# Will this change to a Trainium2 kernel pass its check?

The kernel runs 3 model parts in a row (internlm, longf, tinymoe) on the 8 cores of one Trainium2 chip. It is written with Tile and Bass and kept as a source tree under src/, which a build step joins into one file. The check builds it, runs it in the instruction-level simulator with the race detector on, and compares the outputs with a reference. The source before the change passes.

## The change

~~~diff
--- a/src/internlm/attend.py
+++ b/src/internlm/attend.py
@@ -37,7 +37,7 @@
     softmax.turned(k, u, where(k, u)[2], where(k, u)[4], k.nc.scalar)
 def mix_pe(k, u):
     i = ORDER[u // GROUP]
-    free = [(k.s.ve, i + 1), (k.s.me, u) if u else (k.s.gp, 3)]
+    free = [(k.s.ve, i + 1), *([(k.s.me, u)] if u else [])]
     softmax.mix_pe(k, u, k.bank[7][:, 0:128], [k.t.v[:, j] for j in range(i + 1)], free)
 def mixed_dve(k, u):
     i, g = ORDER[u // GROUP], u % GROUP
--- a/src/internlm/output.py
+++ b/src/internlm/output.py
@@ -2,20 +2,18 @@
 from src.internlm.config import BLOCKS, CHUNKS, FIRST, MIX0_IN, MIX_IN, OWN, UNITS, block
 def next_bank(k, b):
     return k.bank[5 + b][:, 0:128]
-def next_pe(k, j, free):
+def next_pe(k, j, b, free):
     pe, t, s = k.nc.tensor, k.t, k.s
-    k.stream.wait(pe, "xo", "wo_next", "wo_rest")
-    for b in range(2):
-        pe.wait_ge(*free[b])
-        pe.matmul(next_bank(k, b), block(t.xo[:, j], b), t.ident, start=True, stop=False, skip_group_check=True)
-    pe.wait_ge(getattr(s, f"x1t{j}"), MIX_IN)
-    for b in range(2):
-        accumulate(pe, next_bank(k, b), ((block(t.wo[:, c], b), t.mixT[:, j, c // 2, c % 2]) for c in range(CHUNKS)), new=False).then_inc(s.ob, 1)
-def next_dve(k, j, n):
-    dve, s = k.nc.vector, k.s
-    for b in range(2):
-        dve.wait_ge(s.ob, 2 * n + b + 1)
-        dve.tensor_copy(k.t.yT[:, j, b], next_bank(k, b)).then_inc(s.yb0, 1)
+    if j == b == 0:
+        k.stream.wait(pe, "xo", "wo_next", "wo_rest")
+    pe.wait_ge(*free)
+    pe.matmul(next_bank(k, b), block(t.xo[:, j], b), t.ident, start=True, stop=False, skip_group_check=True)
+    if b == 0:
+        pe.wait_ge(getattr(s, f"x1t{j}"), MIX_IN)
+    accumulate(pe, next_bank(k, b), ((block(t.wo[:, c], b), t.mixT[:, j, c // 2, c % 2]) for c in range(CHUNKS)), new=False).then_inc(s.ob, 1)
+def next_dve(k, j, b):
+    k.nc.vector.wait_ge(k.s.ob, 2 * j + b + 1)
+    k.nc.vector.tensor_copy(k.t.yT[:, j, b], next_bank(k, b)).then_inc(k.s.yb0, 1)
 def rest_block(k, b):
     return k.bank[1][:, 256 * (b - 2) : 256 * (b - 1)]
 def rest_begin_pe(k):
--- a/src/internlm/plan.py
+++ b/src/internlm/plan.py
@@ -32,10 +32,11 @@
         if h == 0:
             load("x1", rows_of_x(k, 1))
     load("wq", half(t.wq, "w_q", 0), half(t.wq, "w_q", 1))
+    load("x2", rows_of_x(k, 2))
+    by_tile = lambda n: ins["internlm_" + n].rearrange("(i p) e -> p i e", p=128)
+    load("turn", (t.cs[:, 0], by_tile("cos")), (t.cs[:, 1], by_tile("sin")))
 def load_more(k):
-    by_tile = lambda n: k.ins["internlm_" + n].rearrange("(i p) e -> p i e", p=128)
-    k.stream.load("turn", (k.t.cs[:, 0], by_tile("cos")), (k.t.cs[:, 1], by_tile("sin")))
-    for i in range(2, TILES):
+    for i in range(3, TILES):
         k.stream.load(f"x{i}", rows_of_x(k, i))
 def load_output(k):
     t, x, w = k.t, k.ins["internlm_x"], k.ins["internlm_w_o"].rearrange("(c p) n -> p c n", p=128)
--- a/src/longf/attend.py
+++ b/src/longf/attend.py
@@ -31,7 +31,7 @@
     return k.bank[7 - 4 * (u % 2)][0:64, 0:128]
 def mix_pe(k, u):
     t, h, n = where(u)
-    free = [(k.s.me, max(u - 1, FIRST_UNIT))]
+    free = [(k.s.gp, 3)] if u == FIRST_UNIT else [(k.s.me, max(u - 1, FIRST_UNIT))]
     softmax.mix_pe(k, u, mix_bank(k, u), [k.t.vv[:, j, 64 * h : 64 * h + 64] for j in range(n // 128)], free)
 def mixed_dve(k, u):
     t, h, n = where(u)
--- a/src/longf/handover.py
+++ b/src/longf/handover.py
@@ -2,16 +2,16 @@
 from src.common.routes import IDS, order, rank
 from src.internlm.config import tile_of
 from src.longf.config import HALO, LOCAL_TILE, LOCAL_TOKEN, MATES, PARTS, X_IN, X_OUT
-def block(k, arm, j, b, n):
+def block(k, arm, j, b):
     g, t, s, me = k.nc.gpsimd, k.t, k.s, rank(arm)
-    g.wait_ge(s.yb0, n + 1)
+    g.wait_ge(s.yb0, 2 * j + b + 1)
     l, m, lo = LOCAL_TILE[me // MATES][tile_of(me // MATES, j)], me % MATES, 64 * (me % 2)
     part = (t.lx[lo : lo + 64, l, 4 + m // 2], t.yT[0:64, j, b], lo) if b else (t.lx[:, l, m], t.yT[:, j, b], 0)
     send_all(g, arm, {peer: [part] for peer in order(me)[::2]}, getattr(s, f"x2r{l}{b}"), s.x2s)
-def halo(k, arm):
+def halo(k, arm, n):
     g, t, s, me = k.nc.gpsimd, k.t, k.s, rank(arm)
-    g.wait_ge(s.ld, 1)
-    g.wait_ge(s.la, 1)
+    g.wait_ge(s.ld, n)
+    g.wait_ge(s.la, n)
     inner = [(t.kk[:, 0, 256:384], t.kk[:, 0, 128:256], 0), (t.kk[0:64, 1, 256:384], t.kk[0:64, 1, 128:256], 0), (t.vv[:, 2], t.vv[:, 1], 0)]
     send_all(g, arm, {me ^ 4: inner}, s.x2h, s.x2hs)
 def own(k, arm):
--- a/src/longf/plan.py
+++ b/src/longf/plan.py
@@ -17,21 +17,21 @@
 LOCAL = "lk lq ld la xl wj lo st pr rs ct xb xf xt xv up ge dn dc dd zz yb".split()
 REMOTE = [*(f"x2r{l}{b}" for l in range(2) for b in range(2)), "x2h", *(f"x{n}{r}" for n in ("3r", "4b") for r in range(4)), "x4r", "y1r"]
 SENT = ["x2s", "x2hs", "x3s", "x4s", "x4bs", "y1s"]
-def load_heads(k):
+def heads(k):
+    loads = []
     for dst, n in ((k.t.wk2, "w_k"), (k.t.wq2, "w_q"), (k.t.wv2, "w_v")):
         rows = k.ins["longf_" + n].rearrange("(m r) n -> r m n", r=QUARTER)
-        ends = [(dst[64 * a : 64 * a + 64, 4:6], rows[128:QUARTER, a::2]) for a in range(2)]
-        k.stream.load("heads_" + n, (dst[:, 0:4], rows[0:128]), *ends)
+        parts = [(dst[:, 0:4], rows[0:128]), *((dst[64 * a : 64 * a + 64, 4:6], rows[128:QUARTER, a::2]) for a in range(2))]
+        loads += [(j, *part) for j, part in zip(k.stream.book("heads_" + n, len(parts)), parts)]
+    return loads
+def load_small(k):
+    row = lambda n, lo, hi: k.ins["longf_" + n][lo:hi].unsqueeze(0)
     parts = ((B_V, "b_v", 0, 192), (B_Q, "b_q", 0, 192), (B_K, "b_k", 0, 128), (B_3 + 64, "b_k", 128, 192))
-    k.stream.load("biases", *((k.t.rows[64:65, at : at + hi - lo], k.ins["longf_" + n][lo:hi].unsqueeze(0)) for at, n, lo, hi in parts))
-def load_small(k):
-    t, ins = k.t, k.ins
-    row = lambda n, lo, hi: ins["longf_" + n][lo:hi].unsqueeze(0)
-    half = lambda n, h: row(n, HALF * h, HALF * h + HALF).to_broadcast([64, HALF])
-    k.stream.load("bo", (t.rows[0:1, 768:1536], row("b_o", 0, 768)))
-    k.stream.load("vec", *((t.vec[64 * h : 64 * h + 64, j], half(n, h)) for j, n in enumerate(("g_a", "b_a", "g_m", "b_m")) for h in range(2)))
-    k.stream.load("bup", (t.rows[0:1, 0:768], row("b_up", 0, 768)))
-    k.stream.load("bdown", (t.rows[32:33, 0:768], row("b_down", 0, 768)))
+    k.stream.load("biases", *((k.t.rows[64:65, at : at + hi - lo], row(n, lo, hi)) for at, n, lo, hi in parts))
+    for name, n, part, at in (("bo", "b_o", 0, 768), ("bup", "b_up", 0, 0), ("bdown", "b_down", 32, 0)):
+        k.stream.load(name, (k.t.rows[part : part + 1, at : at + 768], row(n, 0, 768)))
+    both = lambda n: k.ins["longf_" + n].rearrange("(h n) -> h n", h=2).unsqueeze(1).to_broadcast([2, 64, HALF])
+    k.stream.load("vec", *((k.t.vec[:, j], both(n)) for j, n in enumerate(("g_a", "b_a", "g_m", "b_m"))))
 def load_rows(k, name, dst, source):
     src = k.ins["longf_" + source].rearrange("(c p) n -> p c n", p=128)
     k.stream.load(name, *((dst[:, c], src[:, c]) for c in range(6)), cut=SHORT)
--- a/src/longf/project.py
+++ b/src/longf/project.py
@@ -1,15 +1,14 @@
 from src.common.matmul import accumulate
 from src.common.types import ACT, ALU
 from src.longf.config import B_3, B_K, B_Q, B_V, CHUNKS, PARTS, SCALE, X_IN
-ORDER = (1, 0)
 KBANK, QBANK = (5, 2), (6, 3)
 def join_pool(k):
     g, t = k.nc.gpsimd, k.t
     k.stream.wait(g, "heads_w_q", "heads_w_k")
     for n, w in enumerate((t.wq2, t.wk2)):
         g.tensor_copy(t.w3[:, :, 64 * n : 64 * n + 64], w[:, :, 128:192]).then_inc(k.s.wj, 1)
-def pe(k, n, free):
-    pe, t, s, l = k.nc.tensor, k.t, k.s, ORDER[n]
+def pe(k, n, l, free):
+    pe, t, s = k.nc.tensor, k.t, k.s
     if n == 0:
         k.stream.wait(pe, "heads_w_k", "heads_w_q", "heads_w_v", "biases")
         pe.wait_ge(s.wj, 2)
@@ -29,15 +28,15 @@
     last.then_inc(s.lk, 1)
     accumulate(pe, qacc[:, 0:128], ((t.wq2[:, c, 0:128], x[c]) for c in range(CHUNKS)), new=False)
     accumulate(pe, qacc[:, 128:320], ((x[c], t.wv2[:, c]) for c in range(CHUNKS)), new=False).then_inc(s.lq, 1)
-def dve(k, n):
-    dve, t, l, acc = k.nc.vector, k.t, ORDER[n], k.bank[KBANK[n]]
+def dve(k, n, l):
+    dve, t, acc = k.nc.vector, k.t, k.bank[KBANK[n]]
     here = slice(128 * l, 128 * l + 128)
     dve.wait_ge(k.s.lk, n + 1)
     dve.tensor_copy(t.kk[:, 0, here], acc[:, 0:128])
     dve.tensor_copy(t.kk[0:64, 1, here], acc[64:128, 128:256])
     dve.tensor_scalar(t.q[0:64, 1, here], acc[0:64, 128:256], SCALE, None, ALU.mult).then_inc(k.s.ld, 1)
-def act(k, n):
-    a, t, l, acc = k.nc.scalar, k.t, ORDER[n], k.bank[QBANK[n]]
+def act(k, n, l):
+    a, t, acc = k.nc.scalar, k.t, k.bank[QBANK[n]]
     a.wait_ge(k.s.lq, n + 1)
     a.activation(t.q[:, 0, 128 * l : 128 * l + 128], acc[:, 0:128], ACT.Copy, scale=SCALE)
     a.copy(t.vv[:, l], acc[:, 128:320]).then_inc(k.s.la, 1)
--- a/src/order/attention.py
+++ b/src/order/attention.py
@@ -12,13 +12,16 @@
         (first if rank(arm) < MATES else second)(k)
 def sp(k):
     plan.load(k)
-    mplan.load_small(k)
+    k.here = k.nc.sync.partition_id() == 0
     plan.load_more(k)
     plan.load_output(k)
-    k.here = k.nc.sync.partition_id() == 0
-    lplan.load_heads(k)
     plan.load_rest(k)
-    mplan.load_pieces(k, 0, 2)
+    heads_left = lplan.heads(k)
+    for n in range(6):
+        mplan.load_parts(k, 0, n, n + 1)
+        for part in heads_left[3 * n // 2 : 3 * (n + 1) // 2]:
+            k.stream.start(*part)
+    mplan.load_small(k)
     lplan.load_small(k)
 def pe(k):
     warm.ones_pe(k, 8, 6)
@@ -31,12 +34,10 @@
     project.pe(k, 0, 8, 16, ("wk", "wv"))
     project.pe(k, 1, 0, 16, ("wk", "wv"))
     project.pe(k, 0, 0, 16, ("wq",))
-    gates.pe(k)
     turn.pe(k, 2)
     project.pe(k, 1, 0, 16, ("wq",))
-    project.pe(k, 2, 0, 3)
+    project.pe(k, 2, 0, 8)
     heads.pe(k, 0)
-    project.pe(k, 2, 3, 8)
     turn.pe(k, 3)
     project.pe(k, 2, 8, 9)
     heads.pe(k, 1)
@@ -55,64 +56,67 @@
     project.pe(k, 3, 9, 12)
     attend.scores_pe(k, 2)
     attend.scores_pe(k, 3)
+    project.pe(k, 3, 12, 16)
     turn.pe(k, 4)
-    project.pe(k, 3, 12, 16)
-    project.pe(k, 4, 0, 4)
     attend.turn_pe(k, 2)
-    project.pe(k, 4, 4, 6)
+    project.pe(k, 4, 0, 2)
     attend.turn_pe(k, 3)
     attend.mix_pe(k, 2)
     heads.pe(k, 3)
+    project.pe(k, 4, 2, 6)
     attend.mix_pe(k, 3)
-    project.pe(k, 4, 6, 8)
     attend.scores_pe(k, 4)
     attend.scores_pe(k, 5)
-    project.pe(k, 4, 8, 10)
+    project.pe(k, 4, 6, 11)
     attend.scores_pe(k, 6)
     attend.scores_pe(k, 7)
-    project.pe(k, 4, 10, 12)
     attend.turn_pe(k, 4)
-    project.pe(k, 4, 12, 14)
+    project.pe(k, 4, 11, 14)
     attend.turn_pe(k, 5)
     attend.mix_pe(k, 4)
     project.pe(k, 4, 14, 16)
     attend.mix_pe(k, 5)
-    attend.turn_pe(k, 6)
-    attend.turn_pe(k, 7)
-    attend.mix_pe(k, 6)
-    attend.mix_pe(k, 7)
     by_half(k, k.nc.tensor, first_pe, second_pe)
 def first_pe(k):
     s = k.s
-    output.next_pe(k, 1, [(s.ex, 6), (s.ex, 6)])
-    heads.pe(k, 4)
-    output.next_pe(k, 0, [(s.yb0, 1), (s.yb0, 2)])
-    attend.scores_pe(k, 8)
-    attend.scores_pe(k, 9)
-    attend.turn_pe(k, 8)
-    lproject.pe(k, 0, (s.yb0, 4))
-    attend.mix_pe(k, 8)
-    attend.turn_pe(k, 9)
-    attend.mix_pe(k, 9)
-    lproject.pe(k, 1, (s.ex, 10))
-def second_pe(k):
-    s = k.s
+    for b in range(2):
+        output.next_pe(k, 0, b, (s.ex, 6))
+    for u in (6, 7):
+        attend.turn_pe(k, u)
+        attend.mix_pe(k, u)
     heads.pe(k, 4)
     attend.scores_pe(k, 8)
     attend.scores_pe(k, 9)
-    output.next_pe(k, 0, [(s.ex, 6), (s.ex, 6)])
+    for b in range(2):
+        output.next_pe(k, 1, b, (s.yb0, b + 1))
     attend.turn_pe(k, 8)
+    attend.mix_pe(k, 8)
     attend.turn_pe(k, 9)
+    lproject.pe(k, 0, 0, (s.yb0, 4))
+    attend.mix_pe(k, 9)
+    lproject.pe(k, 1, 1, (s.ex, 10))
+def second_pe(k):
+    s = k.s
+    for u in (6, 7):
+        attend.turn_pe(k, u)
+        attend.mix_pe(k, u)
+    heads.pe(k, 4)
+    attend.scores_pe(k, 8)
+    attend.scores_pe(k, 9)
+    output.next_pe(k, 0, 0, (s.ex, 6))
+    attend.turn_pe(k, 8)
     attend.mix_pe(k, 8)
+    output.next_pe(k, 0, 1, (s.ex, 6))
+    attend.turn_pe(k, 9)
     attend.mix_pe(k, 9)
-    lproject.pe(k, 0, (s.yb0, 2))
-    output.next_pe(k, 1, [(s.ld, 1), (s.la, 1)])
-    lproject.pe(k, 1, (s.ex, 10))
+    lproject.pe(k, 0, 1, (s.yb0, 2))
+    output.next_pe(k, 1, 0, (s.ld, 1))
+    output.next_pe(k, 1, 1, (s.la, 1))
+    lproject.pe(k, 1, 0, (s.ex, 10))
 def act(k):
     k.nc.scalar.preload_act_table_set("natural_log_exp_and_others")
     for i in range(3):
         norm.act(k, i)
-    gates.act(k)
     project.value_act(k, 0)
     norm.act(k, 3)
     heads.act(k, 0)
@@ -147,13 +151,17 @@
     attend.exp_act(k, 9)
     attend.turned_act(k, 8)
     attend.turned_act(k, 9)
-    for n in range(2):
-        lproject.act(k, n)
+    by_half(k, k.nc.scalar, first_act, second_act)
+def first_act(k):
+    lproject.act(k, 0, 0)
+    lproject.act(k, 1, 1)
+def second_act(k):
+    lproject.act(k, 0, 1)
+    lproject.act(k, 1, 0)
 def dve(k):
     for i in range(2):
         for b in range(2):
             turn.dve(k, i, b)
-    gates.diagonal_dve(k)
     project.products_dve(k, 0)
     turn.dve(k, 2, 0)
     turn.dve(k, 2, 1)
@@ -169,10 +177,10 @@
     attend.mixed_dve(k, 1)
     attend.max_dve(k, 2)
     attend.max_dve(k, 3)
-    turn.dve(k, 4, 0)
     project.products_dve(k, 3)
     project.sums(k, 3, 1, k.nc.vector)
     attend.weigh_dve(k, 2)
+    turn.dve(k, 4, 0)
     attend.weigh_dve(k, 3)
     turn.dve(k, 4, 1)
     attend.mixed_dve(k, 2)
@@ -189,57 +197,68 @@
     attend.mixed_dve(k, 5)
     project.products_dve(k, 4)
     project.sums(k, 4, 1, k.nc.vector)
+    by_half(k, k.nc.vector, first_dve, second_dve)
+def first_dve(k):
+    output.next_dve(k, 0, 0)
+    output.next_dve(k, 0, 1)
     attend.mixed_dve(k, 6)
     attend.mixed_dve(k, 7)
-    by_half(k, k.nc.vector, first_dve, second_dve)
-def first_dve(k):
+    attend.max_dve(k, 8)
+    attend.max_dve(k, 9)
     output.next_dve(k, 1, 0)
-    output.next_dve(k, 0, 1)
+    attend.weigh_dve(k, 8)
+    output.next_dve(k, 1, 1)
+    attend.weigh_dve(k, 9)
+    attend.mixed_dve(k, 8)
+    lproject.dve(k, 0, 0)
+    attend.mixed_dve(k, 9)
+    gates.diagonal_dve(k)
+    lproject.dve(k, 1, 1)
+def second_dve(k):
+    attend.mixed_dve(k, 6)
+    attend.mixed_dve(k, 7)
     attend.max_dve(k, 8)
     attend.max_dve(k, 9)
     attend.weigh_dve(k, 8)
-    attend.weigh_dve(k, 9)
-    lproject.dve(k, 0)
-    attend.mixed_dve(k, 8)
-    attend.mixed_dve(k, 9)
-    lproject.dve(k, 1)
-def second_dve(k):
-    attend.max_dve(k, 8)
-    attend.max_dve(k, 9)
     output.next_dve(k, 0, 0)
-    attend.weigh_dve(k, 8)
     attend.weigh_dve(k, 9)
     attend.mixed_dve(k, 8)
+    output.next_dve(k, 0, 1)
     attend.mixed_dve(k, 9)
-    lproject.dve(k, 0)
+    lproject.dve(k, 0, 1)
+    gates.diagonal_dve(k)
+    output.next_dve(k, 1, 0)
     output.next_dve(k, 1, 1)
-    lproject.dve(k, 1)
+    lproject.dve(k, 1, 0)
 def pool(k):
     consts.pool(k)
     for i in range(3):
         for half in range(2):
             project.sums(k, i, half, k.nc.gpsimd)
-    project.sums(k, 3, 0, k.nc.gpsimd)
-    lproject.join_pool(k)
     for arm in k.nc.gpsimd.switch_core_id(n=IDS):
-        for i in (1, 2, 3):
-            gather.tile(k, arm, i)
+        gather.tile(k, arm, 1)
+        project.sums(k, 3, 0, k.nc.gpsimd)
+        gather.tile(k, arm, 2)
+        gather.tile(k, arm, 3)
         project.sums(k, 4, 0, k.nc.gpsimd)
+        lproject.join_pool(k)
         (first_pool if rank(arm) < MATES else second_pool)(k, arm)
         handover.own(k, arm)
 def first_pool(k, arm):
-    for n, (j, b) in enumerate(((1, 0), (1, 1), (0, 0), (0, 1))):
-        handover.block(k, arm, j, b, n)
+    handover.block(k, arm, 0, 0)
+    handover.block(k, arm, 0, 1)
     gather.first(k, arm)
-    handover.halo(k, arm)
+    handover.block(k, arm, 1, 0)
+    handover.block(k, arm, 1, 1)
     gather.tile(k, arm, 4)
+    handover.halo(k, arm, 2)
 def second_pool(k, arm):
     gather.first(k, arm)
-    handover.block(k, arm, 0, 0, 0)
-    handover.block(k, arm, 0, 1, 1)
+    handover.block(k, arm, 0, 0)
+    handover.block(k, arm, 0, 1)
     gather.tile(k, arm, 4)
-    handover.halo(k, arm)
-    handover.block(k, arm, 1, 0, 2)
-    handover.block(k, arm, 1, 1, 3)
+    handover.halo(k, arm, 1)
+    handover.block(k, arm, 1, 0)
+    handover.block(k, arm, 1, 1)
 PROGRAMS = (consts.act, sp, pool, pe, act, dve)
 
--- a/src/order/longf.py
+++ b/src/order/longf.py
@@ -1,12 +1,14 @@
 from src.internlm import output as first
 from src.longf import attend, handover, plan, scatter
+from src.tinymoe import gates
 from src.tinymoe import plan as mplan
 def sp(k):
     handover.out_sp(k)
     plan.load_output(k)
     plan.load_up(k)
-    mplan.load_pieces(k, 2, 4)
+    mplan.load_pieces(k, 1, 4)
 def pe(k):
+    gates.pe(k)
     first.rest_begin_pe(k)
     for u in (10, 11, 12):
         attend.scores_pe(k, u)
@@ -34,6 +36,7 @@
     for step, u in zip("xxtxttxxtxtt", (10, 11, 10, 12, 11, 12, 13, 14, 13, 15, 14, 15)):
         (attend.exp_act if step == "x" else attend.turned_act)(k, u)
 def dve(k):
+    gates.dve(k)
     steps = {"m": attend.max_dve, "w": attend.weigh_dve, "o": attend.mixed_dve}
     for step, u in zip("mmwmwowoommwmwowoo", (10, 11, 10, 12, 11, 10, 12, 11, 12, 13, 14, 13, 15, 14, 13, 15, 14, 15)):
         steps[step](k, u)
--- a/src/tinymoe/gates.py
+++ b/src/tinymoe/gates.py
@@ -1,4 +1,5 @@
 from src.common.types import ALU
+from src.internlm.config import UNITS
 from src.tinymoe.config import EXPERTS, TOKENS
 def diagonal_dve(k):
     dve, t, gp = k.nc.vector, k.t, k.s.gp
@@ -12,9 +13,10 @@
 def pe(k):
     pe, t, s = k.nc.tensor, k.t, k.s
     pe.wait_ge(s.gp, 2)
+    pe.wait_ge(s.me, UNITS)
     pe.matmul(k.bank[7][:, 0 : EXPERTS * TOKENS], t.ones[0:TOKENS, :], t.diag.rearrange("t e u -> t (e u)"), start=True, stop=True).then_inc(s.gq, 1)
-def act(k):
-    a, t, s = k.nc.scalar, k.t, k.s
-    a.wait_ge(s.gq, 1)
-    a.copy(t.gb.rearrange("p e t -> p (e t)"), k.bank[7][:, 0 : EXPERTS * TOKENS]).then_inc(s.gp, 1)
+def dve(k):
+    dve, t, s = k.nc.vector, k.t, k.s
+    dve.wait_ge(s.gq, 1)
+    dve.tensor_copy(t.gb.rearrange("p e t -> p (e t)"), k.bank[7][:, 0 : EXPERTS * TOKENS]).then_inc(s.gp, 1)
 
~~~

## Review

The diff reorders every engine's program in src/order/attention.py, moving output.next_pe of j 0 ahead of the turns and mixes of units 6 and 7 on the first cores and gates.pe out of the file. This look asks what order the unchanged lines of that file give on the Tensor, Scalar and Vector engines around those hunks, above all for heads, mix, exp and mixed calls.

~~~text
$ cat -n src/order/attention.py | sed -n '105,184p'
105	    attend.turn_pe(k, 9)
106	    attend.mix_pe(k, 8)
107	    attend.mix_pe(k, 9)
108	    lproject.pe(k, 0, (s.yb0, 2))
109	    output.next_pe(k, 1, [(s.ld, 1), (s.la, 1)])
110	    lproject.pe(k, 1, (s.ex, 10))
111	def act(k):
112	    k.nc.scalar.preload_act_table_set("natural_log_exp_and_others")
113	    for i in range(3):
114	        norm.act(k, i)
115	    gates.act(k)
116	    project.value_act(k, 0)
117	    norm.act(k, 3)
118	    heads.act(k, 0)
119	    project.value_act(k, 1)
120	    norm.half_act(k, 0)
121	    heads.act(k, 1)
122	    norm.half_act(k, 1)
123	    attend.exp_act(k, 0)
124	    attend.exp_act(k, 1)
125	    norm.last_act(k)
126	    project.value_act(k, 2)
127	    attend.turned_act(k, 0)
128	    attend.turned_act(k, 1)
129	    heads.act(k, 2)
130	    attend.exp_act(k, 2)
131	    attend.exp_act(k, 3)
132	    project.value_act(k, 3)
133	    attend.turned_act(k, 2)
134	    attend.turned_act(k, 3)
135	    heads.act(k, 3)
136	    attend.exp_act(k, 4)
137	    attend.exp_act(k, 5)
138	    attend.turned_act(k, 4)
139	    attend.exp_act(k, 6)
140	    attend.exp_act(k, 7)
141	    attend.turned_act(k, 5)
142	    attend.turned_act(k, 6)
143	    attend.turned_act(k, 7)
144	    heads.act(k, 4)
145	    project.value_act(k, 4)
146	    attend.exp_act(k, 8)
147	    attend.exp_act(k, 9)
148	    attend.turned_act(k, 8)
149	    attend.turned_act(k, 9)
150	    for n in range(2):
151	        lproject.act(k, n)
152	def dve(k):
153	    for i in range(2):
154	        for b in range(2):
155	            turn.dve(k, i, b)
156	    gates.diagonal_dve(k)
157	    project.products_dve(k, 0)
158	    turn.dve(k, 2, 0)
159	    turn.dve(k, 2, 1)
160	    project.products_dve(k, 1)
161	    turn.dve(k, 3, 0)
162	    turn.dve(k, 3, 1)
163	    attend.max_dve(k, 0)
164	    attend.max_dve(k, 1)
165	    project.products_dve(k, 2)
166	    attend.weigh_dve(k, 0)
167	    attend.weigh_dve(k, 1)
168	    attend.mixed_dve(k, 0)
169	    attend.mixed_dve(k, 1)
170	    attend.max_dve(k, 2)
171	    attend.max_dve(k, 3)
172	    turn.dve(k, 4, 0)
173	    project.products_dve(k, 3)
174	    project.sums(k, 3, 1, k.nc.vector)
175	    attend.weigh_dve(k, 2)
176	    attend.weigh_dve(k, 3)
177	    turn.dve(k, 4, 1)
178	    attend.mixed_dve(k, 2)
179	    attend.mixed_dve(k, 3)
180	    attend.max_dve(k, 4)
181	    attend.max_dve(k, 5)
182	    attend.weigh_dve(k, 4)
183	    attend.max_dve(k, 6)
184	    attend.max_dve(k, 7)
~~~

The diff drops the wait on gp at 3 in mix_pe for unit 0 and moves gates.act, which incremented gp, to a Vector copy. This look asks which lines of src/ increment or wait on the semaphores gp, gq, ob, yb0, ve, ex and me.

~~~text
$ grep -rnE '\b(s|k\.s)\.(gp|gq|ob|yb0|ve|ex|me)\b|"(gp|gq|ob|yb0|ve|ex|me)"' src
src/tinymoe/gates.py:4:    dve, t, gp = k.nc.vector, k.t, k.s.gp
src/tinymoe/gates.py:14:    pe.wait_ge(s.gp, 2)
src/tinymoe/gates.py:15:    pe.matmul(k.bank[7][:, 0 : EXPERTS * TOKENS], t.ones[0:TOKENS, :], t.diag.rearrange("t e u -> t (e u)"), start=True, stop=True).then_inc(s.gq, 1)
src/tinymoe/gates.py:18:    a.wait_ge(s.gq, 1)
src/tinymoe/gates.py:19:    a.copy(t.gb.rearrange("p e t -> p (e t)"), k.bank[7][:, 0 : EXPERTS * TOKENS]).then_inc(s.gp, 1)
src/internlm/output.py:13:        accumulate(pe, next_bank(k, b), ((block(t.wo[:, c], b), t.mixT[:, j, c // 2, c % 2]) for c in range(CHUNKS)), new=False).then_inc(s.ob, 1)
src/internlm/output.py:17:        dve.wait_ge(s.ob, 2 * n + b + 1)
src/internlm/output.py:18:        dve.tensor_copy(k.t.yT[:, j, b], next_bank(k, b)).then_inc(s.yb0, 1)
src/internlm/project.py:10:        pe.wait_ge(k.s.ve, i - 1)
src/internlm/project.py:45:    a.activation(t.v[:, i], k.bank[2 + i % 2][:, 384:512], ACT.Copy, scale=t.rms[:, i : i + 1]).then_inc(k.s.ve, 1)
src/internlm/attend.py:20:        free += [(k.s.ex, u - 1)] if u >= GROUP else []
src/internlm/attend.py:22:        free += [(k.s.ve, TILES)] if g else [(k.s.ex, u)]
src/internlm/attend.py:34:    free = [(k.s.ex, 9)] if u == 9 else [(k.s.te, u), (k.s.ke, 2 if u < GROUP else 3)]
src/internlm/attend.py:40:    free = [(k.s.ve, i + 1), (k.s.me, u) if u else (k.s.gp, 3)]
src/internlm/gather.py:5:    k.nc.gpsimd.wait_ge(k.s.me, GROUP * (ORDER.index(i) + 1))
src/common/softmax.py:22:    act.activation(ring(k, "p", u, n), s[:, 0:n], ACT.Exp, bias=k.t.stat[:, u, 0:1], accum_out=k.t.stat[:, u, 1:2]).then_inc(k.s.ex, 1)
src/common/softmax.py:25:    dve.wait_ge(k.s.ex, u + 1)
src/common/softmax.py:55:    copy(dst, mix).then_inc(k.s.me, 1)
src/order/attention.py:87:    output.next_pe(k, 1, [(s.ex, 6), (s.ex, 6)])
src/order/attention.py:89:    output.next_pe(k, 0, [(s.yb0, 1), (s.yb0, 2)])
src/order/attention.py:93:    lproject.pe(k, 0, (s.yb0, 4))
src/order/attention.py:97:    lproject.pe(k, 1, (s.ex, 10))
src/order/attention.py:103:    output.next_pe(k, 0, [(s.ex, 6), (s.ex, 6)])
src/order/attention.py:108:    lproject.pe(k, 0, (s.yb0, 2))
src/order/attention.py:110:    lproject.pe(k, 1, (s.ex, 10))
src/longf/handover.py:7:    g.wait_ge(s.yb0, n + 1)
src/longf/handover.py:26:        k.nc.sync.wait_ge(k.s.yb0, 4 if rank(arm) < MATES else 2)
src/longf/output.py:10:    pe.wait_ge(s.ex, FIRST_UNIT + UNITS)
src/longf/mlp.py:30:        pe.wait_ge(s.me, FIRST_UNIT + UNITS)
src/longf/attend.py:14:        free = {1: [], 2: [(k.s.ex, FIRST_UNIT)]}.get(u - FIRST_UNIT, [(k.s.ex, u - 2)])
src/longf/attend.py:34:    free = [(k.s.me, max(u - 1, FIRST_UNIT))]
src/longf/scatter.py:7:        g.wait_ge(s.me, FIRST_UNIT + UNITS)
src/longf/scatter.py:14:    k.nc.sync.wait_ge(k.s.me, FIRST_UNIT + UNITS)
~~~

The grep showed ob and yb0 only in those lines; turn, heads and the dve order past line 184 were not shown there. output.next_pe of j 0 on the first cores now waits for ex at 6, beside its loads and x1t0, and runs before the turns and mixes of units 6 and 7. This look asks which banks src/internlm/attend.py gives each unit, and what its waits guard.

~~~text
$ cat -n src/internlm/attend.py | sed -n '1,60p'
1	from src.common import softmax
2	from src.internlm.config import FIRST, GROUP, ORDER, TILES
3	def where(k, u):
4	    i, g = ORDER[u // GROUP], u % GROUP
5	    if i == 0:
6	        return i, g, 128, k.bank[0][:, 128 * g : 128 * g + 128], k.bank16[4]
7	    if i < TILES - 1:
8	        return i, g, 128 * (i + 1), k.bank[5 + g], k.bank16[4]
9	    two = k.every[:, 0:2] if g == 0 else k.every[:, 2:4]
10	    return i, g, 640, two.rearrange("p b n -> p (b n)"), k.bank16[1 if g else 4]
11	def both(engine, u, sem):
12	    if ORDER[u // GROUP] == 0:
13	        engine.wait_ge(sem, (u | 1) + 1)
14	def scores_pe(k, u):
15	    i, g, n, s, _ = where(k, u)
16	    free = [] if g else [(k.s.ke, i + 1)]
17	    if i == 0:
18	        free += [(k.s.xe, 2 * TILES)]
19	    elif i < TILES - 1:
20	        free += [(k.s.ex, u - 1)] if u >= GROUP else []
21	    else:
22	        free += [(k.s.ve, TILES)] if g else [(k.s.ex, u)]
23	    q, keys = k.t.qkT[:, g, 128 * i : 128 * i + 128], k.t.qkT[:, 2]
24	    softmax.scores_pe(k, u, s, [(q, keys[:, lo : min(lo + 512, n)], lo) for lo in range(0, n, 512)], [(k.t.causal, n - 128)], free)
25	def max_dve(k, u):
26	    both(k.nc.vector, u, k.s.sc)
27	    softmax.max_dve(k, u, where(k, u)[3], where(k, u)[2])
28	def exp_act(k, u):
29	    both(k.nc.scalar, u, k.s.mx)
30	    softmax.exp_act(k, u, where(k, u)[3], where(k, u)[2])
31	def weigh_dve(k, u):
32	    softmax.weigh_dve(k, u, where(k, u)[2])
33	def turn_pe(k, u):
34	    free = [(k.s.ex, 9)] if u == 9 else [(k.s.te, u), (k.s.ke, 2 if u < GROUP else 3)]
35	    softmax.turn_pe(k, u, where(k, u)[2], where(k, u)[4], free)
36	def turned_act(k, u):
37	    softmax.turned(k, u, where(k, u)[2], where(k, u)[4], k.nc.scalar)
38	def mix_pe(k, u):
39	    i = ORDER[u // GROUP]
40	    free = [(k.s.ve, i + 1), (k.s.me, u) if u else (k.s.gp, 3)]
41	    softmax.mix_pe(k, u, k.bank[7][:, 0:128], [k.t.v[:, j] for j in range(i + 1)], free)
42	def mixed_dve(k, u):
43	    i, g = ORDER[u // GROUP], u % GROUP
44	    mix, mine = k.bank[7][:, 0:128], k.t.mine[:, i]
45	    if i == 0:
46	        softmax.mixed(k, u, mix.rearrange("e (d t) -> e d t", t=FIRST), mine.rearrange("e (d h t) -> e h d t", h=GROUP, t=FIRST)[:, g], k.nc.vector)
47	    else:
48	        softmax.mixed(k, u, mix, mine[:, 128 * g : 128 * g + 128], k.nc.vector)
~~~

The grep also placed the increment of me at src/common/softmax.py line 55, and mix_pe of the diff calls softmax.mix_pe. This look asks how softmax.mix_pe uses its free list and what the mixed copy waits for before it increments me.

~~~text
$ cat -n src/common/softmax.py | sed -n '1,60p'
1	from src.common.matmul import accumulate
2	from src.common.types import ACT, ALU, X
3	SECOND = 10
4	def ring(k, name, u, n):
5	    return getattr(k.t, name if u < SECOND else name + "2")[:, u % 2, 0:n]
6	def scores_pe(k, u, s, parts, masks, free):
7	    pe = k.nc.tensor
8	    for sem, value in free:
9	        pe.wait_ge(sem, value)
10	    todo = [(a, b, lo, True) for a, b, lo in parts] + [(k.t.ident, m, lo, False) for m, lo in masks]
11	    for n, (a, b, lo, new) in enumerate(todo):
12	        last = pe.matmul(s[:, lo : lo + b.shape[-1]], a, b, start=new, stop=n == len(todo) - 1, skip_group_check=True)
13	    last.then_inc(k.s.sc, 1)
14	def max_dve(k, u, s, n):
15	    k.nc.vector.wait_ge(k.s.sc, u + 1)
16	    k.nc.vector.tensor_reduce(k.t.stat[:, u, 0:1], s[:, 0:n], X, ALU.max, negate=True).then_inc(k.s.mx, 1)
17	def exp_act(k, u, s, n):
18	    act = k.nc.scalar
19	    if u >= 2:
20	        act.wait_ge(k.s.nm, u - 1)
21	    act.wait_ge(k.s.mx, u + 1)
22	    act.activation(ring(k, "p", u, n), s[:, 0:n], ACT.Exp, bias=k.t.stat[:, u, 0:1], accum_out=k.t.stat[:, u, 1:2]).then_inc(k.s.ex, 1)
23	def weigh_dve(k, u, n):
24	    dve = k.nc.vector
25	    dve.wait_ge(k.s.ex, u + 1)
26	    dve.reciprocal(k.t.stat[:, u, 2:3], k.t.stat[:, u, 1:2]).then_inc(k.s.rc, 1)
27	    if u >= 2:
28	        dve.wait_ge(k.s.pt, u - 1)
29	    dve.wait_ge(k.s.rc, u + 1)
30	    dve.tensor_scalar(ring(k, "pn", u, n), ring(k, "p", u, n), k.t.stat[:, u, 2:3], None, ALU.mult).then_inc(k.s.nm, 1)
31	def turn_pe(k, u, n, bank, free):
32	    pe = k.nc.tensor
33	    for sem, value in free:
34	        pe.wait_ge(sem, value)
35	    pe.wait_ge(k.s.nm, u + 1)
36	    for lo in range(0, n, 128):
37	        last = pe.transpose(bank[:, lo : lo + 128], ring(k, "pn", u, n)[:, lo : lo + 128], k.t.ident)
38	    last.then_inc(k.s.pt, 1)
39	def turned(k, u, n, bank, engine):
40	    if u >= 2:
41	        engine.wait_ge(k.s.pv, u - 1)
42	    engine.wait_ge(k.s.pt, u + 1)
43	    copy = engine.tensor_copy if engine is k.nc.vector else engine.copy
44	    copy(ring(k, "pT", u, n), bank[:, 0:n]).then_inc(k.s.te, 1)
45	def mix_pe(k, u, mix, values, free):
46	    pe = k.nc.tensor
47	    for sem, value in free:
48	        pe.wait_ge(sem, value)
49	    pe.wait_ge(k.s.te, u + 1)
50	    weights = ring(k, "pT", u, 128 * len(values))
51	    accumulate(pe, mix, ((v, weights[:, 128 * j : 128 * j + 128]) for j, v in enumerate(values))).then_inc(k.s.pv, 1)
52	def mixed(k, u, mix, dst, engine):
53	    engine.wait_ge(k.s.pv, u + 1)
54	    copy = engine.tensor_copy if engine is k.nc.vector else engine.copy
55	    copy(dst, mix).then_inc(k.s.me, 1)
~~~

The grep placed a wait on me at src/internlm/gather.py line 5 of the gather that the diff reorders on Pool. This look asks what gather.tile and gather.first send, to which cores, and which semaphore of the receiver counts it.

~~~text
$ cat -n src/internlm/gather.py | sed -n '1,40p'
1	from src.common.exchange import send_all
2	from src.common.routes import NEAR, order, rank
3	from src.internlm.config import FIRST, GROUP, MATES, MIX0_OUT, ORDER, OWN
4	def done(k, i):
5	    k.nc.gpsimd.wait_ge(k.s.me, GROUP * (ORDER.index(i) + 1))
6	def tile(k, arm, i):
7	    g, t, s, me = k.nc.gpsimd, k.t, k.s, rank(arm)
8	    done(k, i)
9	    die, j = divmod(i - 1, OWN)
10	    to = t.mixT[:, j, me].rearrange("e h t -> e (h t)")
11	    send_all(g, arm, {peer: [(to, t.mine[:, i], 0)] for peer in order(me) if peer // MATES == die}, getattr(s, f"x1t{j}"), s.x1s)
12	def first(k, arm):
13	    g, t, s, me = k.nc.gpsimd, k.t, k.s, rank(arm)
14	    done(k, 0)
15	    to, mine = t.mixT0[:, me].rearrange("e h t -> e (h t)"), t.mine[:, 0].rearrange("e (d n) -> e d n", n=GROUP * FIRST)
16	    send_all(g, arm, {peer: [(to, mine[:, peer // MATES], 0)] for peer in order(me)}, s.x1r0, s.x1s0, NEAR, 8)
17	def sent_first(k, engine):
18	    engine.wait_ge(k.s.x1s0, MIX0_OUT)
~~~

The three files gave the order: unit pairs follow ORDER, tile 0 uses bank 0, middle tiles banks 5 and 6, mixes bank 7, and gather.tile sends to x1t0 or x1t1. The diff also calls stream.book, stream.start, load_parts and by_half. This look asks where those are defined and what ORDER, UNITS, OWN and the shared tile placement are.

~~~text
$ grep -rnE 'def (book|start|wait|load|load_parts|load_pieces|load_small|load_rest|load_output|load_more|by_half|tile_of|send_all|place|alloc\w*)\b|^(ORDER|UNITS|OWN|GROUP|MATES|TILES|LOCAL_TILE|FIRST_UNIT|EXPERTS|TOKENS|MIX_IN)\b|\bdiag\b|"vec"|\bdiag=|"gb"|\bgb\b' src
src/tinymoe/gates.py:10:        last = dve.tensor_scalar(t.diag[:, e], t.ident[0:TOKENS, 0:TOKENS], t.gtf[:, e : e + 1], None, ALU.mult)
src/tinymoe/gates.py:15:    pe.matmul(k.bank[7][:, 0 : EXPERTS * TOKENS], t.ones[0:TOKENS, :], t.diag.rearrange("t e u -> t (e u)"), start=True, stop=True).then_inc(s.gq, 1)
src/tinymoe/gates.py:19:    a.copy(t.gb.rearrange("p e t -> p (e t)"), k.bank[7][:, 0 : EXPERTS * TOKENS]).then_inc(s.gp, 1)
src/tinymoe/experts.py:31:    gate = t.gb[:, e].unsqueeze(1).to_broadcast([128, BLOCKS, TOKENS])
src/tinymoe/config.py:2:EXPERTS = 5
src/tinymoe/plan.py:12:    "gtf": (R4 + 6464, (96, 5), F32), "gb": (R4 + 6496, (128, 5, 96), F32), "xn": (R4 + 8416, (128, 384), BF), "hown": (R4 + 9184, (64, 12, 32), BF), "hx": (R2 + 32128, (64, 3, 12, 32), BF),
src/tinymoe/plan.py:13:    "tb": (R4 + 9952, (96, 192), BF), "onesf": (LAST, (64, 64), F32), "pickr": (LAST + 256, (64, 32), F32), "picked": (LAST + 384, (64, 12, 32), BF), "diag": (R2 + 19072, (96, 5, 96), BF),
src/tinymoe/plan.py:28:def load_small(k):
src/tinymoe/plan.py:39:def load_parts(k, j, lo, hi):
src/tinymoe/plan.py:47:def load_pieces(k, lo, hi):
src/internlm/config.py:1:TOKENS, WIDTH, HEAD = 640, 2048, 128
src/internlm/config.py:2:TILES = 5
src/internlm/config.py:4:GROUP = 2
src/internlm/config.py:6:UNITS = TILES * GROUP
src/internlm/config.py:7:ORDER = (1, 2, 3, 0, 4)
src/internlm/config.py:8:MATES, OWN = 4, 2
src/internlm/config.py:16:def tile_of(die, j):
src/internlm/plan.py:22:def load(k):
src/internlm/plan.py:35:def load_more(k):
src/internlm/plan.py:40:def load_output(k):
src/internlm/plan.py:52:def load_rest(k):
src/common/arena.py:29:def place(nc, places):
src/common/stream.py:7:    def book(self, name, count):
src/common/stream.py:12:    def start(self, n, dst, src, cut=None):
src/common/stream.py:20:    def load(self, name, *parts, cut=None):
src/common/stream.py:23:    def wait(self, engine, *names):
src/common/exchange.py:18:def send_all(g, arm, moves, recv, sent, own=ALL, rows=4):
src/order/attention.py:10:def by_half(k, engine, first, second):
src/longf/config.py:4:MATES = 4
src/longf/config.py:6:OWN = 64
src/longf/config.py:9:FIRST_UNIT = 10
src/longf/config.py:10:UNITS = 6
src/longf/config.py:12:LOCAL_TILE = ({1: 0, 2: 1}, {4: 0, 3: 1})
src/longf/config.py:16:MIX_IN, MIX_OUT = 4, 4 * 4
src/longf/output.py:31:    k.stream.wait(dve, "vec")
src/longf/project.py:4:ORDER = (1, 0)
src/longf/plan.py:11:    "y1b": (R2 + 34432, (128, 384), BF), "rows": (R2 + 35200, (128, 1536), BF), "vec": (R2 + 38272, (128, 4, 384), BF),
src/longf/plan.py:27:def load_small(k):
src/longf/plan.py:32:    k.stream.load("vec", *((t.vec[64 * h : 64 * h + 64, j], half(n, h)) for j, n in enumerate(("g_a", "b_a", "g_m", "b_m")) for h in range(2)))
src/longf/plan.py:38:def load_output(k):
(42 lines in all)
~~~

The grep gave ORDER as (1, 2, 3, 0, 4), UNITS as 10, LOCAL_TILE per die, and diag at R2 + 19072 in src/tinymoe/plan.py. The diff books head loads first and starts them after each load_parts call. This look asks how src/common/stream.py numbers loads, waits on them, and whether it remembers waits per engine inside switched arms.

~~~text
$ cat -n src/common/stream.py | sed -n '1,50p'
1	from math import prod
2	RING, SHORT, BIG = 16, 1024, 2**15
3	class Stream:
4	    def __init__(self, nc, tc):
5	        self.nc, self.ring = nc, [tc.alloc_semaphore(f"ring{n}") for n in range(RING)]
6	        self.numbers, self.next, self.window, self.big = {}, 0, RING, []
7	    def book(self, name, count):
8	        assert name not in self.numbers, name
9	        self.numbers[name] = range(self.next, self.next + count)
10	        self.next += count
11	        return self.numbers[name]
12	    def start(self, n, dst, src, cut=None):
13	        if n >= RING:
14	            self.there(self.nc.sync, n - RING)
15	        if prod(dst.shape) >= BIG:
16	            if self.window < RING and len(self.big) >= self.window:
17	                self.there(self.nc.sync, self.big[-self.window])
18	            self.big += [n] if n not in self.big else []
19	        self.nc.sync.dma_start(dst, src, max_dma_last_dim=cut).then_inc(self.ring[n % RING], 16)
20	    def load(self, name, *parts, cut=None):
21	        for n, (dst, src) in zip(self.book(name, len(parts)), parts):
22	            self.start(n, dst, src, cut)
23	    def wait(self, engine, *names):
24	        for name in names:
25	            for part in range(len(self.numbers[name])):
26	                self.wait_part(engine, name, part)
27	    def wait_part(self, engine, name, part):
28	        self.there(engine, self.numbers[name][part])
29	    def there(self, engine, n):
30	        engine.wait_ge(self.ring[n % RING], 16 * (n // RING + 1))
~~~

The grep placed load, load_more, load_output and load_rest in src/internlm/plan.py, which the diff moves ahead of or behind other loads. This look asks where that file places its tiles in R2 and R4, which of them lie at the bytes of diag, gb or gtf, and what waits stand inside the load functions.

~~~text
$ cat -n src/internlm/plan.py | sed -n '1,65p'
1	from src.common.arena import A, B, PIECE, R1, R4
2	from src.common.routes import IDS, rank
3	from src.common.types import BF, F32
4	from src.internlm.config import CHUNKS, FIRST, MATES, OWN, TILES, columns_of, tile_of
5	W = B + PIECE
6	PLACES = {
7	    "gain": (R1, (128, 16), BF), "cs": (R1 + 32, (128, 2, 5, 64), BF), "ssq": (R1 + 1312, (128, 8), F32), "rms": (R1 + 1344, (128, 8), F32),
8	    "lnv": (R1 + 1376, (128, 8), F32), "stat": (R1 + 1408, (128, 16, 4), F32), "rot": (R1 + 1664, (128, 2, 4, 3, 64), F32),
9	    "qk": (R1 + 7808, (128, 2, 3, 128), BF), "qkT": (R1 + 9344, (128, 3, 640), BF), "v": (R1 + 13184, (128, 5, 128), BF), "hT": (R1 + 14464, (128, 2, 16, 128), BF),
10	    "p": (R1 + 22656, (128, 2, 640), BF), "pn": (R1 + 25216, (128, 2, 640), BF), "pT": (R1 + 27776, (128, 2, 640), BF),
11	    "mine": (R1 + 30336, (128, 5, 256), BF), "xo": (R1 + 32896, (128, 2, 512), BF), "xo0": (R1 + 34944, (64, 512), BF),
12	    "yT": (R1 + 36992, (128, 2, 4, 128), BF), "yT0": (R1 + 39040, (128, 4, 64), BF), "yn": (R1 + 39552, (128, 2, 512), BF), "yn0": (R1 + 38528, (64, 512), BF),
13	    "junk": (R4, (128, 2048), BF),
14	    "x": (A, (128, 5, 2048), BF), "wq": (A + 20480, (128, 16, 256), BF), "wk": (A + 28672, (128, 16, 128), BF), "wv": (A + 32768, (128, 16, 128), BF),
15	    "wo": (W, (128, 16, 512), BF), "mixT": (W + 16384, (128, 2, 8, 2, 128), BF), "mixT0": (W + 24576, (128, 8, 2, 64), BF),
16	}
17	LOCAL = "idl con sq tx xe acc rp ra ve kt ke sc mx ex rc nm pt te pv me ob yb0 oo ys nt nv".split()
18	REMOTE = ["x1r0", "x1t0", "x1t1", "y0r"]
19	SENT = ["x1s", "x1s0", "y0s"]
20	def rows_of_x(k, i):
21	    return k.t.x[:, i], k.ins["internlm_x"][128 * i : 128 * i + 128, :]
22	def load(k):
23	    t, ins, load = k.t, k.ins, k.stream.load
24	    by_chunk = lambda n: ins["internlm_" + n].rearrange("(p c) n -> p c n", c=CHUNKS)
25	    half = lambda dst, n, h: (dst[:, 8 * h : 8 * h + 8], by_chunk(n)[:, 8 * h : 8 * h + 8])
26	    load("x0", rows_of_x(k, 0))
27	    load("gain", (t.gain, ins["internlm_g_a"].rearrange("(p c) -> p c", c=CHUNKS)))
28	    numbers = {w: k.stream.book(w, 2) for w in ("wk", "wv")}
29	    for h in range(2):
30	        for w in ("wk", "wv"):
31	            k.stream.start(numbers[w][h], *half(getattr(t, w), "w_" + w[1], h))
32	        if h == 0:
33	            load("x1", rows_of_x(k, 1))
34	    load("wq", half(t.wq, "w_q", 0), half(t.wq, "w_q", 1))
35	def load_more(k):
36	    by_tile = lambda n: k.ins["internlm_" + n].rearrange("(i p) e -> p i e", p=128)
37	    k.stream.load("turn", (k.t.cs[:, 0], by_tile("cos")), (k.t.cs[:, 1], by_tile("sin")))
38	    for i in range(2, TILES):
39	        k.stream.load(f"x{i}", rows_of_x(k, i))
40	def load_output(k):
41	    t, x, w = k.t, k.ins["internlm_x"], k.ins["internlm_w_o"].rearrange("(c p) n -> p c n", p=128)
42	    numbers = k.stream.book("xo", 4), k.stream.book("wo_next", 4)
43	    for arm in k.nc.sync.switch_core_id(n=IDS):
44	        die = rank(arm) // MATES
45	        rows = x[128 * tile_of(die, 0) : 128 * tile_of(die, OWN)].rearrange("(j p) n -> p j n", j=OWN)
46	        own = [(t.xo[:, :, to : to + n], rows[:, :, lo : lo + n]) for lo, to, n in columns_of(rank(arm))]
47	        own += [(t.xo0[:, to : to + n], x[FIRST * die : FIRST * die + FIRST, lo : lo + n]) for lo, to, n in columns_of(rank(arm))]
48	        lo, to, n = columns_of(rank(arm))[0]
49	        first = [(t.wo[:, c : c + 4, to : to + n], w[:, c : c + 4, lo : lo + n]) for c in range(0, CHUNKS, 4)]
50	        for j, part in zip((*numbers[0], *numbers[1]), (*own, *first)):
51	            k.stream.start(j, *part)
52	def load_rest(k):
53	    w, numbers = k.ins["internlm_w_o"].rearrange("(c p) n -> p c n", p=128), k.stream.book("wo_rest", 4)
54	    for arm in k.nc.sync.switch_core_id(n=IDS):
55	        lo, to, n = columns_of(rank(arm))[1]
56	        for j, c in zip(numbers, range(0, CHUNKS, 4)):
57	            k.stream.start(j, k.t.wo[:, c : c + 4, to : to + n], w[:, c : c + 4, lo : lo + n])
~~~

The grep placed load_small, load_parts and load_pieces in src/tinymoe/plan.py, with gtf at R4 + 6464 and gb at R4 + 6496. This look asks which bytes the loads of gt and the pieces write, what they wait for, and how load_parts counts against load_pieces when piece 0 is loaded by six parts.

~~~text
$ cat -n src/tinymoe/plan.py | sed -n '1,60p'
1	from src.common.arena import LAST, R1, R2, R4, SLOTS
2	from src.common.stream import SHORT
3	from src.common.types import BF, F32
4	from src.internlm.config import MIX0_OUT, MIX_OUT, TILES, UNITS
5	from src.internlm.norm import there
6	from src.longf.config import X_OUT
7	from src.tinymoe.config import CHUNKS, PIECES
8	PLACES = {
9	    "h": (R1 + 41600, (128, 3, 12, 32), BF), "y2": (R2 + 28288, (96, 1536), BF), "part": (R2 + 3712, (128, 12, 96), BF),
10	    "sg": (R2 + 19072, (128, 2, 4, 96), F32), "hid3": (R2 + 12928, (128, 2, 4, 96), BF),
11	    "got": (R4, (128, 8, 96), BF), "goth": (R4 + 1536, (64, 8, 96), BF), "gm": (R4 + 6400, (128, 12), BF), "gt": (R4 + 6432, (96, 5), BF),
12	    "gtf": (R4 + 6464, (96, 5), F32), "gb": (R4 + 6496, (128, 5, 96), F32), "xn": (R4 + 8416, (128, 384), BF), "hown": (R4 + 9184, (64, 12, 32), BF), "hx": (R2 + 32128, (64, 3, 12, 32), BF),
13	    "tb": (R4 + 9952, (96, 192), BF), "onesf": (LAST, (64, 64), F32), "pickr": (LAST + 256, (64, 32), F32), "picked": (LAST + 384, (64, 12, 32), BF), "diag": (R2 + 19072, (96, 5, 96), BF),
14	    **{f"piece{j}": (SLOTS[j % len(SLOTS)], (128, 4, 1536) if kind == "down" else (128, 12, 512), BF) for j, (kind, _) in enumerate(PIECES)},
15	}
16	LOCAL = "gp gq rq xs hp hw hr hs mg mu sl sb hd dw yy pd pa sm su".split()
17	REMOTE = [*(f"x5r{r}" for r in range(3)), "x6r0", "x6r1", "x7r"]
18	SENT = ["x5s", "x6s", "x7s"]
19	EARLY = 12
20	def room(k, j):
21	    s = k.s
22	    if j >= len(SLOTS):
23	        return [(s.mg, 1), (s.mu, 1), (s.mg, 2)][j - len(SLOTS) : j - len(SLOTS) + 1]
24	    zone_a = [(s.tx, 2 * TILES), (s.sq, there(TILES - 1)), (s.acc, TILES)]
25	    units = [(s.pv, UNITS)]
26	    sends = [(s.nt, 2), (s.x1s, MIX_OUT), (s.x1s0, MIX0_OUT), (s.x2s, X_OUT)]
27	    return [[(s.tx, 6), (s.sq, 9)], [], zone_a, zone_a, units, units, [(s.lo, 1)], [(s.oo, 2)], [(s.oo, 2)], sends, [(s.up, 3)], [(s.dn, 2)]][j]
28	def load_small(k):
29	    k.stream.load("gates", (k.t.gt, k.ins["tinymoe_gates"][:]))
30	    k.stream.load("gm", (k.t.gm, k.ins["tinymoe_g_m"].rearrange("(p c) -> p c", c=CHUNKS)))
31	def parts_of(k, j):
32	    kind, e = PIECES[j]
33	    dst, src = getattr(k.t, f"piece{j}"), k.ins["tinymoe_w_" + kind][e]
34	    if kind == "down":
35	        src, step = src.rearrange("(f p) n -> p f n", p=128), 1
36	    else:
37	        src, step = src.rearrange("(p c) n -> p c n", c=CHUNKS), 2 if j < EARLY else 4
38	    return [(dst[:, c : c + step], src[:, c : c + step]) for c in range(0, dst.shape[1], step)]
39	def load_parts(k, j, lo, hi):
40	    name, parts = f"piece{j}", parts_of(k, j)
41	    if lo == 0:
42	        for sem, value in room(k, j):
43	            k.nc.sync.wait_ge(sem, value)
44	        k.stream.book(name, len(parts))
45	    for n, part in list(zip(k.stream.numbers[name], parts))[lo:hi]:
46	        k.stream.start(n, *part, SHORT if j < EARLY else None)
47	def load_pieces(k, lo, hi):
48	    for j in range(lo, hi):
49	        load_parts(k, j, 0, CHUNKS)
~~~

The stream starts number n after n - 16 arrives; nine booked heads and six parts of piece 0 stay below 16. No call in stream.py remembers a wait. Open: on die 0 cores yT may now be sent into lx before mixed_dve of unit 6, and diag is written and read later. This look asks where src/longf/plan.py places lx, wk2, w3 and whatever lies at R2 + 19072.

~~~text
$ cat -n src/longf/plan.py | sed -n '1,62p'
1	from src.common.arena import C, R2
2	from src.common.stream import SHORT
3	from src.common.types import BF, F32
4	from src.longf.config import B_3, B_K, B_Q, B_V, HALF, QUARTER
5	PLACES = {
6	    "q": (R2, (128, 2, 256), BF), "kk": (R2 + 1024, (128, 2, 384), BF), "vv": (R2 + 2560, (128, 3, 192), BF),
7	    "lx": (R2 + 3712, (128, 2, 6, 128), BF), "p2": (R2 + 6784, (128, 2, 384), BF), "lown": (R2 + 8320, (128, 6, 64), BF), "lmix": (R2 + 9088, (64, 3, 256), BF),
8	    "mixo": (R2 + 10624, (128, 6, 64), BF), "tmp": (R2 + 11392, (128, 384), F32), "x1": (R2 + 12928, (128, 384), F32),
9	    "x1b": (R2 + 14464, (128, 384), BF), "x1T": (R2 + 15232, (128, 3, 2, 64), BF), "xg": (R2 + 16000, (128, 4, 3, 2, 64), BF), "hid": (R2 + 19072, (128, 6, 256), BF),
10	    "part2": (R2 + 22144, (128, 2, 768), BF), "w3": (R2 + 22144, (128, 6, 128), BF), "pn2": (R2 + 25216, (128, 2, 384), BF), "pT2": (R2 + 26752, (128, 2, 384), BF), "got2": (R2 + 28288, (128, 4, 384), BF), "x1l": (R2 + 31360, (128, 384), BF),
11	    "y1b": (R2 + 34432, (128, 384), BF), "rows": (R2 + 35200, (128, 1536), BF), "vec": (R2 + 38272, (128, 4, 384), BF),
12	    "bn": (R2 + 41408, (128, 6), F32), "mv": (R2 + 41440, (128, 2), F32),
13	    "ln": (R2 + 41472, (128, 8), F32),
14	    "wq2": (C, (128, 6, 192), BF), "wk2": (C + 2304, (128, 6, 192), BF), "wv2": (C + 4608, (128, 6, 192), BF), "wo2": (C + 6912, (128, 6, 768), BF),
15	    "wu": (C + 16128, (128, 6, 768), BF), "wd": (C + 25344, (128, 6, 768), BF),
16	}
17	LOCAL = "lk lq ld la xl wj lo st pr rs ct xb xf xt xv up ge dn dc dd zz yb".split()
18	REMOTE = [*(f"x2r{l}{b}" for l in range(2) for b in range(2)), "x2h", *(f"x{n}{r}" for n in ("3r", "4b") for r in range(4)), "x4r", "y1r"]
19	SENT = ["x2s", "x2hs", "x3s", "x4s", "x4bs", "y1s"]
20	def load_heads(k):
21	    for dst, n in ((k.t.wk2, "w_k"), (k.t.wq2, "w_q"), (k.t.wv2, "w_v")):
22	        rows = k.ins["longf_" + n].rearrange("(m r) n -> r m n", r=QUARTER)
23	        ends = [(dst[64 * a : 64 * a + 64, 4:6], rows[128:QUARTER, a::2]) for a in range(2)]
24	        k.stream.load("heads_" + n, (dst[:, 0:4], rows[0:128]), *ends)
25	    parts = ((B_V, "b_v", 0, 192), (B_Q, "b_q", 0, 192), (B_K, "b_k", 0, 128), (B_3 + 64, "b_k", 128, 192))
26	    k.stream.load("biases", *((k.t.rows[64:65, at : at + hi - lo], k.ins["longf_" + n][lo:hi].unsqueeze(0)) for at, n, lo, hi in parts))
27	def load_small(k):
28	    t, ins = k.t, k.ins
29	    row = lambda n, lo, hi: ins["longf_" + n][lo:hi].unsqueeze(0)
30	    half = lambda n, h: row(n, HALF * h, HALF * h + HALF).to_broadcast([64, HALF])
31	    k.stream.load("bo", (t.rows[0:1, 768:1536], row("b_o", 0, 768)))
32	    k.stream.load("vec", *((t.vec[64 * h : 64 * h + 64, j], half(n, h)) for j, n in enumerate(("g_a", "b_a", "g_m", "b_m")) for h in range(2)))
33	    k.stream.load("bup", (t.rows[0:1, 0:768], row("b_up", 0, 768)))
34	    k.stream.load("bdown", (t.rows[32:33, 0:768], row("b_down", 0, 768)))
35	def load_rows(k, name, dst, source):
36	    src = k.ins["longf_" + source].rearrange("(c p) n -> p c n", p=128)
37	    k.stream.load(name, *((dst[:, c], src[:, c]) for c in range(6)), cut=SHORT)
38	def load_output(k):
39	    load_rows(k, "wo2", k.t.wo2, "w_o")
40	def load_up(k):
41	    load_rows(k, "wu", k.t.wu, "w_up")
42	def load_down(k):
43	    load_rows(k, "wd", k.t.wd, "w_down")
~~~

The plans name bases R1, R2, R4, A, B, SLOTS, LAST and PIECE from src/common/arena.py without values. This look asks what those offsets are, so that lx, diag, piece 0 and the head weights can be compared with x, wq, wk, wv, wo and the tiles of consts.

~~~text
$ cat -n src/common/arena.py | sed -n '1,50p'
1	from src.common.types import BF, F32
2	CONST = 16512
3	R1 = CONST + 3136
4	R2 = R1 + 43904
5	R4 = R2 + 41504
6	A = R4 + 10336
7	PIECE = 12288
8	B = A + 3 * PIECE
9	C = B + 38912
10	LAST = C + 3 * PIECE
11	assert LAST + 1152 <= 229344
12	SLOTS = [A, B, A + PIECE, A + 2 * PIECE, R1 + 1664, R1 + 13952, C, B + PIECE, B + 2 * PIECE, R1 + 26240, C + PIECE, C + 2 * PIECE]
13	BANKS = {
14	    0: "x transposed (chunks 0..7); scores of units 6, 7 and 8; scores of longf units 12, 15; longf output, down and the sum of its parts; expert sum",
15	    1: "x transposed (chunks 8..15); q/k transposed of tiles 3, 4; scores of unit 8; weights of unit 9; internlm output, the rest and tile 0; longf down; expert sum",
16	    2: "q/k/v, even tiles; scores of unit 9; longf k of tile 0; weights of odd longf units; longf up; expert sum",
17	    3: "q/k/v, odd tiles; scores of unit 9; longf q/v of tile 0; mix of odd longf units; longf up; gate, even",
18	    4: "q/k transposed of tiles 0..2, weights of a unit transposed; x1 transposed; norms; up, even",
19	    5: "scores, even units; internlm output for longf; longf k of tile 1; longf up; gate, odd; added slices",
20	    6: "scores, odd units; internlm output for longf; longf q/v of tile 1; y0 turned back; longf down; up, odd",
21	    7: "gates of the expert layer; mix of a unit; y0 of tile 0 turned back; longf down; rows of the expert layer (5 and 6 too); expert sum",
22	}
23	class Places:
24	    def __init__(self, tensors):
25	        self.tensors, self.used = tensors, set()
26	    def __getattr__(self, name):
27	        self.used.add(name)
28	        return self.tensors[name]
29	def place(nc, places):
30	    return Places({n: nc.alloc_sbuf_tensor_at(n, list(shape), dtype, offset=at)[:] for n, (at, shape, dtype) in places.items()})
31	def banks(nc):
32	    every = nc.alloc_psum_tensor("banks", [128, 8, 512], F32)
33	    return [every[:, b] for b in range(8)], [every[:, b].bitcast(BF) for b in range(8)], every[:]
~~~

The longf plan put lx and w3 in R2, and the tinymoe plan diag, where internlm/plan.py places nothing; hid and sg share diag's bytes. The diff makes die 0 cores project local tile 0 first, so ld and la at 1 now mean another tile there. This look asks what src/longf/attend.py waits for before it reads q, kk and vv, and which banks units 10 and 11 use.

~~~text
$ cat -n src/longf/attend.py | sed -n '1,50p'
1	from src.common import softmax
2	from src.common.consts import RANKED
3	from src.longf.config import FIRST_UNIT, HALO, HEADS
4	def where(u):
5	    t, h = divmod(u - FIRST_UNIT, HEADS)
6	    return t, h, 256 + 128 * t
7	def scores_bank(k, u):
8	    return k.bank[(5, 6, 0)[(u - FIRST_UNIT) % 3]]
9	def scores_pe(k, u):
10	    t, h, n = where(u)
11	    if u == FIRST_UNIT:
12	        free = [(k.s.ld, 2), (k.s.la, 2), (k.s.con, RANKED)]
13	    else:
14	        free = {1: [], 2: [(k.s.ex, FIRST_UNIT)]}.get(u - FIRST_UNIT, [(k.s.ex, u - 2)])
15	    if u == FIRST_UNIT + HEADS:
16	        free = [*free, (k.s.x2h, HALO)]
17	    rows, b = slice(64 * (h % 2), 64 * (h % 2) + 64), h // 2
18	    masks = [(k.t.near, 128)] if t == 0 else [(k.t.far, 0), (k.t.near, 256)]
19	    softmax.scores_pe(k, u, scores_bank(k, u), [(k.t.q[rows, b, 128 * t : 128 * t + 128], k.t.kk[rows, b, 0:n], 0)], masks, free)
20	def max_dve(k, u):
21	    softmax.max_dve(k, u, scores_bank(k, u), where(u)[2])
22	def exp_act(k, u):
23	    softmax.exp_act(k, u, scores_bank(k, u), where(u)[2])
24	def weigh_dve(k, u):
25	    softmax.weigh_dve(k, u, where(u)[2])
26	def turn_pe(k, u):
27	    softmax.turn_pe(k, u, where(u)[2], k.bank16[4 - 2 * (u % 2)], [(k.s.te, u - 1)])
28	def turned_act(k, u):
29	    softmax.turned(k, u, where(u)[2], k.bank16[4 - 2 * (u % 2)], k.nc.scalar)
30	def mix_bank(k, u):
31	    return k.bank[7 - 4 * (u % 2)][0:64, 0:128]
32	def mix_pe(k, u):
33	    t, h, n = where(u)
34	    free = [(k.s.me, max(u - 1, FIRST_UNIT))]
35	    softmax.mix_pe(k, u, mix_bank(k, u), [k.t.vv[:, j, 64 * h : 64 * h + 64] for j in range(n // 128)], free)
36	def mixed_dve(k, u):
37	    t, h, n = where(u)
38	    softmax.mixed(k, u, mix_bank(k, u), k.t.lmix[:, h, 128 * t : 128 * t + 128], k.nc.vector)
~~~

The last lines answered the question: longf scores of unit 10 wait for ld and la at 2, so the swapped projection order is covered there, and the scores of units 10 and 11 use banks 5 and 6. No opened hazard fires on the lines read. Still open are the DMA shapes of vec and the life of ones. Does the check of the changed kernel agree with passes?

## Verdict

1. The change moves gates.pe and the copy of its result to the start of longf, lets die 0 cores run output.next of j 0 before the turns and mixes of units 6 and 7, swaps their projection order and reorders loads.
2. Bank 7: mix_pe of unit 0 loses gp at 3, but gates.pe now waits for me at 10. mix_pe of unit 10 waits for gp at 3, which gates.dve gives, so each reader is ordered.
3. Banks 5 and 6: ORDER is (1, 2, 3, 0, 4). Units 6 and 7 use bank 0, so ex at 6 covers units 4 and 5, the last scores there before next_pe.
4. Cycles: next_pe of j 0 needs x1t0. gather.tile of 1 and of 3 need me at 2 and 6, reached before the halves split. Each DVE step stands behind the PE step it needs.
5. Projection order: LOCAL_TILE gives die 0 tile 1 as 0 and die 1 tile 3 as 1, matching the new arguments. halo waits for 2 on die 0 and 1 on die 1. Longf scores wait for ld and la at 2.
6. Loads: start waits for n - 16. Nine booked heads and six parts of piece 0 make 15, so no start waits for an unstarted load.
7. Memory: lx and diag lie in R2, where internlm places nothing. hid and sg share diag's bytes, likely written later.
8. Open: whether the DMA takes [2, 64, HALF] into [128, HALF], where ones lies, and the inside of send_all. The vec shape weighs most and is likely accepted.

Forecast: passes.

## The check

~~~text
tile_stack_internlm_longf_tinymoe.py: 44 modules, 1787 lines
Relative error of output 0 in the simulator: 3.439e-03
Relative error of output 1 in the simulator: 5.690e-03
Relative error of output 2 in the simulator: 6.907e-03
1 passed
~~~

## What the pass rests on

The check passed, with 1 passed printed, so no hazard fired, and the lines do not show why. The diff's handover.halo waits for ld and la at 2 on die 0 cores, and ld at 1 covers only local tile 0 there. This look asks when send_all of src/common/exchange.py, seen in the earlier definition grep, reads its sources.

~~~text
$ cat -n src/common/exchange.py | sed -n '1,50p'
1	from concourse.bass import Dst, RemoteDMATransfer
2	from src.common.routes import ALL, near, rank, route, shares
3	def send(g, to, out, in_, recv, sent):
4	    pid, rid, mask = to
5	    g.remote_dma(out, in_, recv, sent, pid, rid, mask)
6	def port(partition):
7	    return partition % 32 // 4 * 2 + partition // 64
8	def dealt(moves, engines, turn, rows):
9	    visits = {}
10	    for out, in_, base in moves:
11	        for lo in range(0, out.shape[0], rows):
12	            visits.setdefault(port(base + lo), []).append((out[lo : lo + rows], in_[lo : lo + rows]))
13	    pieces = [(p, visits[p][n]) for n in range(max(map(len, visits.values()))) for p in sorted(visits) if n < len(visits[p])]
14	    for e in range(engines):
15	        mine = pieces[e::engines]
16	        first = turn * max(1, len({p for p, _ in mine}) // 4) % len(mine)
17	        yield [piece for _, piece in mine[first:] + mine[:first]]
18	def send_all(g, arm, moves, recv, sent, own=ALL, rows=4):
19	    transfers = []
20	    for close in (True, False):
21	        peers = [p for p in moves if near(arm, p) == close]
22	        for peer, engines in zip(peers, shares(own if close else route(arm, peers[0])[2], len(peers)) if peers else ()):
23	            pid, rid, _ = route(arm, peer)
24	            for engine, pieces in zip(engines, dealt(moves[peer], len(engines), rank(arm), rows)):
25	                pieces = [([in_], [Dst(out, rid=rid, pnc=pid, write_sem=recv)]) for out, in_ in pieces]
26	                transfers.append(RemoteDMATransfer(dma_engine_mask=1 << engine, pieces=pieces))
27	    g.remote_dma_fused(transfers, local_sem=sent)
~~~

The die 0 order is shown by the diff: Pool runs gather.tile of 4, whose wait is me at 10, and then halo, while Vector may still have lproject.dve of local tile 1 to run. This look asks how the library raises RaceCondition or an uninitialized read when a send reads bytes before they are written.

~~~text
$ grep -rnE 'RaceCondition|[Uu]ninitialized|potentially conflicting' lib/concourse
(library or docs, not printed)
~~~

The grep named where the library declares RaceCondition and the option for uninitialized reads, but not which is raised first; send_all hands its sources to one remote_dma_fused call, and its own lines hold no wait. This patch lowers the die 0 count of halo from 2 to 1. Does the check then stop on kk or vv of local tile 1?

On die 0 cores the changed order projects local tile 0 first, so ld and la reach 1 before local tile 1 is in kk and vv. The argument 2 makes handover.halo wait for local tile 1, which it sends from kk columns 128 to 256 and vv at 1. With 1, Pool can pass after gather.tile of 4, whose me at 10 precedes lproject.dve of tile 1 on Vector, so the send reads bytes not yet written or not ordered after their write.

~~~diff
--- a/src/order/attention.py
+++ b/src/order/attention.py
@@ -251,7 +251,7 @@
     handover.block(k, arm, 1, 0)
     handover.block(k, arm, 1, 1)
     gather.tile(k, arm, 4)
-    handover.halo(k, arm, 2)
+    handover.halo(k, arm, 1)
 def second_pool(k, arm):
     gather.first(k, arm)
     handover.block(k, arm, 0, 0)
~~~

Fails on die 0 cores, workers 1 to 4: likely a bad read, an uninitialized read of kk or vv by Pool's remote DMA in halo; if the write comes first, a RaceCondition on the same bytes.

~~~text
tile_stack_internlm_longf_tinymoe.py: 44 modules, 1787 lines
E   concourse.bass_interp.WorkerFailure: Worker process crashed during simulation: 1 (exit code 1), 2 (exit code 1), 3 (exit code 1), 4 (exit code 1)
E   Worker 1 raised RuntimeError: Attempt to read data for sbuf tensor timed_kernel/kk_137 (id: 49) accessed memory that's uninitialized [len(self.mem_ids) = 113]
E   caused by RuntimeError: in instruction I-4753: OpDebugInfo(OpDebugInfoData { op_name: None, tensorizer_id: None, filename: Some("tile_stack_internlm_longf_tinymoe.py"), lineno: Some(279), bass_funcname: Some("common_exchange__send_all"), kernel_name: Some("test_tile_stack_internlm_longf_tinymoe:timed_kernel"), 
E   (The other workers' errors are in this exception's `raised`, and on stderr.)
1 failed
~~~

## Why

In src/order/attention.py die 0 cores now project local tile 0 first and local tile 1 second. In src/longf/handover.py, halo sends kk columns 128:256 and vv at 1, the places of local tile 1; on die 0 ld and la reach 1 with local tile 0, so halo waits there for 2. Die 1 cores still project local tile 1 first and wait for 1. The changed source passed; with die 0's count lowered to 1, workers 1 to 4 crashed, and worker 1 reported an uninitialized read of kk in send_all. That run lowered both waits together, so it does not separate ld from la, and no run isolates the other reorderings. In these runs halo held where its count matched local tile 1's place in the projection order, and failed where die 0's count was one lower.

Read before the verdict: src/order/attention.py:105-184, src/internlm/attend.py:1-60, src/common/softmax.py:1-60, src/internlm/gather.py:1-40, src/common/stream.py:1-50, src/internlm/plan.py:1-65, src/tinymoe/plan.py:1-60, src/longf/plan.py:1-62, src/common/arena.py:1-50, src/longf/attend.py:1-50.
